# Will this change to a Trainium2 kernel pass its check?

The kernel runs 3 model parts in a row (gemma, jetmoe, whisper) on the 8 cores of one Trainium2 chip. It is written with Tile and Bass and kept as a source tree under src/, which a build step joins into one file. The check builds it, runs it in the instruction-level simulator with the race detector on, and compares the outputs with a reference. The source before the change passes.

## The change

~~~diff
--- a/src/gemma/mlp.py
+++ b/src/gemma/mlp.py
@@ -47,7 +47,7 @@
 def send_hidden(k, g, t, n):
     k.ex_hid.gather(k.hid[t, g][:], k.hid_mine[n % len(k.hid_mine)][:])
 ORDER = [(r, g, j) for some in (range(6), (6, 7)) for g in range(NG) for r in some for j in range(3)]
-SHARE_BEHIND, FINISH_BEHIND = 8, 44
+SHARE_BEHIND, FINISH_BEHIND = 8, 60
 def down(k, t):
     y = k.bank("y2", [P, COLS], turn=t)
     pairs = [(k.hid[t, g][:, r, j, :], k.w_down[9 * r + 3 * g + j]) for r, g, j in ORDER]
@@ -64,7 +64,7 @@
     y, zg = (tile[:].rearrange("p r c -> p (r c)") for tile in (k.y_all[t], k.zg_all))
     r = scale(k, t, "z")
     for cols in (slice(0, first), slice(first, D)):
-        k.nc.vector.scalar_tensor_tensor(
+        k.last_finished = k.nc.vector.scalar_tensor_tensor(
             out=y[:, cols], in0=zg[:, cols], scalar=r, in1=y[:, cols], op0=ALU.mult, op1=ALU.add
         )
         yield
--- a/src/gemma/order.py
+++ b/src/gemma/order.py
@@ -145,7 +145,6 @@
     k.zg_all = k.tile("wr", "zg_all", [P, N_CORES, COLS])
     k.row["z"], k.rows["z"] = (k.tile("wr", n, [P, P], F32) for n in ("row_z", "rows_z"))
     k.ex_out = Exchange(k.net, [tile[:] for tile in (*k.y_all, k.rows["z"], k.zg_all)], sends=9, lanes=9, stream="out")
-    send_residual(k, 3)
     products = [down(k, t) for t in range(NT)]
     run(products[0], 1)
     k.hidden_sent = next(products[0])
@@ -157,13 +156,15 @@
         if t == 1:
             k.ex_hid.settle()
             k.ex.settle()
-        else:
-            finish(k, t - 2)
+        if t == 2:
+            send_residual(k, 3)
+        if t == 3:
+            finish(k, 1)
             k.ex_out.release(k.x1)
         yield
         run(products[t], 1)
-        if t == 3:
-            finish(k, 2)
+        if t > 1:
+            finish(k, 2 * t - 4)
         run(products[t])
     yield
     share(k, 3, "z")
--- a/src/jetmoe/config.py
+++ b/src/jetmoe/config.py
@@ -35,7 +35,7 @@
     + [(16, 3, 12, 4), (19, 2, 12, 4), (21, 1, 12, 4)]
 )
 SPENT_FROM = len(DOWN) - RING
-RING_PARTS = (0, 2, 4, 6, RING, 2 * N_PIECES + len(DOWN))
+RING_PARTS = (0, 2, 4, RING, 2 * N_PIECES + len(DOWN))
 BESIDE = dict(dmas=4, flight=6)
 COMPLETE = (7, 11, 14, 14)
 SEND_BEHIND = COMPLETE[1]
--- a/src/jetmoe/order.py
+++ b/src/jetmoe/order.py
@@ -59,29 +59,28 @@
     between()
     transpose_half(k, b, 1, "scalar")
     gather_tile(k, b)
-def third_tile(k):
+def last_tiles(k):
     sum_squares(k, 1)
     norm_scales(k, 0)
     gather_tile(k, 2)
-    sum_squares(k, 2)
+    transpose_half(k, 2, 0, "vector")
+    transpose_half(k, 2, 1, "scalar")
+    gather_tile(k, 3)
+    for b in (2, 3):
+        sum_squares(k, b)
     for h in range(2):
-        transpose_half(k, 2, h, "vector")
-    shared_products(k, 0)
-    k.hs_first = shared_activate(k, 0)
-def last_tile(k):
-    sum_squares(k, 3)
-    transpose_half(k, 3, 1, "vector")
-    gather_tile(k, 3)
-    transpose_half(k, 3, 0, "vector")
+        transpose_half(k, 3, h, "vector")
     norm_scales(k, 1)
 def connect(k):
     remote = [k.hs_all[:], k.sx[0:OWN, :], k.x_next[:], *(tile[:] for tile in k.y_recv)]
     k.ex = Exchange(k.net, remote, sends=3 + len(BATCHES) + 2, lanes=len(BATCHES) + 1)
 def before_routed(k):
+    shared_products(k, 0)
+    hs = [shared_activate(k, 0)]
+    shared_products(k, 1)
     slot_scales_prepare(k)
-    shared_products(k, 1)
     slot_scales(k)
-    hs = [k.hs_first, shared_activate(k, 1)]
+    hs.append(shared_activate(k, 1))
     evacuate_gathered(k, (ND - 1,))
     shared_products(k, 2)
     shared_turn(k, 0, hs[0])
--- a/src/jetmoe/shared.py
+++ b/src/jetmoe/shared.py
@@ -2,13 +2,13 @@
 from src.common.evacuate import copy
 from src.common.matmul import accumulate, turn
 from src.jetmoe.config import DSL, FSA, FSB, FSJ, FSL, N_BANKS, ND, OWN, STRIDE, TB
+def shared_bank(k, b):
+    return k.ps[(0, N_BANKS - 1)[b % 2]]
 def shared_products(k, b):
-    bank = (0, N_BANKS - 1)[b % 2]
-    k.shared_ps = k.ps[bank] if b else k.bank(bank, [P, 512])
-    out = k.shared_ps[:, 0 : 2 * FSL].rearrange("p (n f) -> p n f", n=2)
+    out = shared_bank(k, b)[:, 0 : 2 * FSL].rearrange("p (n f) -> p n f", n=2)
     accumulate(k.nc, out, [(k.xT[:, j, ts(b, P)], k.ws[:, :, j, :]) for j in range(ND)])
 def shared_activate(k, b, p=None):
-    nc, bank = k.nc, k.shared_ps
+    nc, bank = k.nc, shared_bank(k, b)
     rs = k.rstd[:, b : b + 1]
     def by_block(ap):
         return ap.rearrange("p (i j) -> p j i", j=FSJ)
--- a/src/schedule.py
+++ b/src/schedule.py
@@ -27,21 +27,20 @@
     jetmoe.receive(j, gemma.handed(g))
     for t in range(3):
         run(tail, 1)
-        if t:
-            jetmoe.load_routed(j, t)
+        if t == 0:
+            jetmoe.load_routed(j, 1)
         jetmoe.route(j, t)
     run(tail, 1)
     jetmoe.tile_ahead(j, 0, between=lambda: run(tail, 1))
     jetmoe.tile_ahead(j, 1)
     run(tail, 1)
-    jetmoe.third_tile(j)
-    jetmoe.last_tile(j)
+    jetmoe.load_routed(j, 2, after=g.last_finished)
+    jetmoe.last_tiles(j)
     run(tail)
     jetmoe.connect(j)
-    jetmoe.load_routed(j, 3, after=j.last_turned)
     for t in range(4):
         gemma.store(g, t)
-    jetmoe.load_routed(j, 4)
+    jetmoe.load_routed(j, 3)
 def jetmoe_to_whisper(j, w):
     head, tail = whisper.prepare(w), jetmoe.combine(j)
     run(head, 1)
~~~

## Review

The change moves sends, finish(0), weight loads and the shared-expert products, and drops the bank call in shared_products. In src/jetmoe/order.py, which steps does the change reorder?

~~~text
$ cat -n src/jetmoe/order.py | sed -n '1,80p'
1	from src.common.arena import Space
2	from src.common.base import ACTF, N_CORES
3	from src.common.exchange import Exchange
4	from src.common.handover import Handed
5	from src.common.matmul import make_zeros
6	from src.common.plan import JETMOE
7	from src.common.program import Layer
8	from src.jetmoe.combine import collect, copy_sums, finish_sums, hand_on, send_rows, start_sums, store
9	from src.jetmoe.config import BATCHES, BLOCKS_BEFORE, D, E, ND, OWN, TB
10	from src.jetmoe.dispatch import (
11	    evacuate_gathered, gather_tile, norm_scales, slot_scales, slot_scales_prepare, sum_squares, transpose_half,
12	)
13	from src.jetmoe.down import down_section
14	from src.jetmoe.fallback import overflow_counts, overflow_flag, overflow_limits, recompute_dense
15	from src.jetmoe.loads import keep_own_rows, load_routed, load_shared, load_small
16	from src.jetmoe.owners import (
17	    load_slots_in_use, load_window_starts, owned_mask, owned_positions, owner_totals, weigh_rows, weigh_turn,
18	    window_starts,
19	)
20	from src.jetmoe.plan import place_tiles
21	from src.jetmoe.route import make_constants, pick_mine, route_counts, route_positions, routing_products
22	from src.jetmoe.routed import gate_section, up_section, up_start_section
23	from src.jetmoe.shared import shared_activate, shared_gather_send, shared_products, shared_rows_exchange, shared_turn
24	class Jetmoe(Layer):
25	    def __init__(self, program):
26	        super().__init__(program, "jetmoe", Space(program.arena, "jetmoe", JETMOE, {}))
27	def begin(k):
28	    place_tiles(k)
29	    load_small(k)
30	    make_constants(k)
31	def prefetch(k, after):
32	    load_shared(k, after)
33	    load_routed(k, 0)
34	    k.nc.scalar.preload_act_table(ACTF.Silu)
35	    make_zeros(k, "late")
36	def receive(k, handed):
37	    k.x, k.x_rows = handed.columns(D), handed.rows[:, 0:D]
38	def route(k, step):
39	    if step == 0:
40	        route_counts(k)
41	        owned_mask(k)
42	        owner_totals(k)
43	        overflow_limits(k)
44	    elif step == 1:
45	        routing_products(k)
46	        route_positions(k)
47	        window_starts(k)
48	        overflow_counts(k)
49	        owned_positions(k)
50	        pick_mine(k)
51	        weigh_rows(k)
52	    else:
53	        sum_squares(k, 0)
54	        overflow_flag(k)
55	        weigh_turn(k)
56	        load_slots_in_use(k)
57	def tile_ahead(k, b, between=lambda: None):
58	    transpose_half(k, b, 0, "vector")
59	    between()
60	    transpose_half(k, b, 1, "scalar")
61	    gather_tile(k, b)
62	def third_tile(k):
63	    sum_squares(k, 1)
64	    norm_scales(k, 0)
65	    gather_tile(k, 2)
66	    sum_squares(k, 2)
67	    for h in range(2):
68	        transpose_half(k, 2, h, "vector")
69	    shared_products(k, 0)
70	    k.hs_first = shared_activate(k, 0)
71	def last_tile(k):
72	    sum_squares(k, 3)
73	    transpose_half(k, 3, 1, "vector")
74	    gather_tile(k, 3)
75	    transpose_half(k, 3, 0, "vector")
76	    norm_scales(k, 1)
77	def connect(k):
78	    remote = [k.hs_all[:], k.sx[0:OWN, :], k.x_next[:], *(tile[:] for tile in k.y_recv)]
79	    k.ex = Exchange(k.net, remote, sends=3 + len(BATCHES) + 2, lanes=len(BATCHES) + 1)
80	def before_routed(k):
~~~

In src/gemma/order.py, in what order do the last sections run, and where do sends, settles and releases of ex_out stand?

~~~text
$ cat -n src/gemma/order.py | sed -n '96,175p'
96	    mlp_input(k, 1)
97	    load_gate_up(k, 1, k.last_x1T)
98	    keep_warm(k, 4, 5)
99	    residual(k, 2)
100	    share(k, 1, "x")
101	def first_group(k):
102	    k.free("hid0", "hid1", "hid2", "hid3")
103	    k.hid = {(t, g): k.tile(f"hid{t}", f"hid{t}{g}", [P, N_CORES, 3, P]) for t in range(NT) for g in range(NG)}
104	    s = [mlp_scale(k, t) for t in range(NT)]
105	    u = [gate_up(k, 0, t, t) for t in range(NT)]
106	    run(u[0], 1)
107	    share(k, 2, "x")
108	    mlp_input(k, 2)
109	    run(u[0], 1)
110	    residual(k, 3)
111	    play((u[0], 1), (s[0], 1))
112	    share(k, 3, "x")
113	    mlp_input(k, 3)
114	    play((u[1], 1), s[0], u[0], (u[1], 1), (s[1], 1), (u[1], 1), s[1], u[1], (u[2], 3), (s[2], 1))
115	    k.ex.settle()
116	    k.ex_hid = Exchange(k.net, [tile[:] for tile in k.hid.values()], sends=12, lanes=5, stream="hid")
117	    load_gate_up(k, 2, None)
118	    k.free("wo")
119	    load_down(k, [("wo", 8)])
120	    send_hidden(k, 0, 0, 0)
121	    send_hidden(k, 0, 1, 1)
122	    play((u[3], 1), s[2], u[2])
123	    send_hidden(k, 0, 2, 2)
124	    play((u[3], 1), (s[3], 1), (u[3], 1), s[3], u[3])
125	    send_hidden(k, 0, 3, 3)
126	    k.free("w0")
127	    load_down(k, [("w0", 21)])
128	def other_groups(k):
129	    for n in range(NT, NG * NT):
130	        g, t = divmod(n, NT)
131	        if n >= len(k.hid_mine):
132	            k.ex_hid.release(k.hid_mine[n % len(k.hid_mine)])
133	        gate_up_pipeline(k, g, t, n)
134	        send_hidden(k, g, t, n)
135	        if n == 7:
136	            k.free("w1")
137	            load_down(k, [("w1", 7)])
138	            yield
139	def output(k, first):
140	    k.free("w2", "wr")
141	    k.y_mine = [k.tile("w2", f"y_mine{t}", [P, COLS]) for t in range(NT)]
142	    k.y_all = [k.tile("w2", f"y{t}", [P, N_CORES, COLS], at=GEMMA_Y[0] - GEMMA["w2"][0] + t * 2 * D) for t in range(NT)]
143	    k.zg = [k.tile("wr", f"zg{t}", [P, COLS], F32) for t in range(2)]
144	    k.zg += [k.tile("wr", "zg2", [P, COLS], F32, at=0), k.tile("wr", "zg3", [P, COLS])]
145	    k.zg_all = k.tile("wr", "zg_all", [P, N_CORES, COLS])
146	    k.row["z"], k.rows["z"] = (k.tile("wr", n, [P, P], F32) for n in ("row_z", "rows_z"))
147	    k.ex_out = Exchange(k.net, [tile[:] for tile in (*k.y_all, k.rows["z"], k.zg_all)], sends=9, lanes=9, stream="out")
148	    send_residual(k, 3)
149	    products = [down(k, t) for t in range(NT)]
150	    run(products[0], 1)
151	    k.hidden_sent = next(products[0])
152	    yield
153	    run(products[0])
154	    for t in (1, 2, 3):
155	        run(products[t], 1)
156	        share(k, t - 1, "z")
157	        if t == 1:
158	            k.ex_hid.settle()
159	            k.ex.settle()
160	        else:
161	            finish(k, t - 2)
162	            k.ex_out.release(k.x1)
163	        yield
164	        run(products[t], 1)
165	        if t == 3:
166	            finish(k, 2)
167	        run(products[t])
168	    yield
169	    share(k, 3, "z")
170	    send_unscaled(k, 3)
171	    yield
172	    yield from finish_here(k, 3, first)
173	    k.ex_out.settle()
174	def handed(k):
175	    return Handed([tile[:].rearrange("p r c -> p (r c)") for tile in k.y_all], k.out)
~~~

The output section sends residual 3 before the down products, finishes tiles 0 and 1 before the yield of rounds 2 and 3, and settles at its end. How does Exchange count sends and lanes?

~~~text
$ cat -n src/common/exchange.py | sed -n '1,80p'
1	import concourse.bass as bass
2	from concourse.kernels.custom_comms import collective
3	from src.common.base import ALL, ALU
4	from src.common.peers import Peers
5	RING = 51
6	EVERY_ENGINE = 16
7	class Net:
8	    def __init__(self, tc):
9	        self.tc, self.nc, self.peers, self.opened = tc, tc.nc, Peers(tc), 0
10	    def block(self, buffers, slots, stream):
11	        n = slots if self.opened else RING
12	        self.opened += 1
13	        return self.tc.collective(replica_groups=ALL, shared_outs=list(buffers), sems=n, stream=stream)
14	class Exchange:
15	    def __init__(self, net, buffers, sends, lanes, stream=None, tally=False):
16	        self.tc, self.nc, self.peers = net.tc, net.nc, net.peers
17	        self.block = net.block(buffers, sends + lanes, stream)
18	        self.cc = self.block.__enter__()
19	        slots = list(self.cc.sems)[-(sends + lanes) :]
20	        self.arrivals, self.lanes, self.tally = slots[:sends], slots[sends:], tally
21	        self.unread = []
22	        self.to_root = []
23	    def _lane(self, wanted=True):
24	        if not wanted:
25	            return None
26	        lane = self.lanes.pop(0)
27	        self.lanes.append(lane)
28	        while not self.tally and any(u[0] is lane for u in self.unread):
29	            self._settle_oldest()
30	        return lane
31	    def _close(self):
32	        if self.block is not None:
33	            self.block.__exit__(None, None, None)
34	            self.block = None
35	    def _sent(self, lane, count, sources):
36	        self._close()
37	        if lane is not None:
38	            self.unread.append((lane, count, sources))
39	    @property
40	    def last_send(self):
41	        return self.cc.last_trigger
42	    def everyone(self, dst, src, announce=True, lane=True, **pattern):
43	        arrived, lane = self.arrivals.pop(0), self._lane(lane)
44	        how = {} if lane is None else {"local_sem": lane}
45	        inc = self.cc.remote_dma_broadcast_einops(dst, src, remote_sem=arrived, **how, **pattern)
46	        self._sent(lane, self.nc.gpsimd.remote_dma_broadcast_local_sem_inc, [src])
47	        if announce:
48	            self.announce((arrived, inc, [dst]))
49	        return arrived, inc, [dst]
50	    def scatter(self, dst, src, pattern, **how):
51	        return self.everyone(dst, src, rearrange=pattern, **how)
52	    def gather(self, dst, src):
53	        free = " ".join("abcd"[: len(src.shape) - 1])
54	        return self.everyone(dst, src, repeat=f"R p {free} -> S p R {free}")
55	    def announce(self, arrival):
56	        sem, inc, buffers = arrival
57	        self.cc.wait_inc(sem, inc, acquire=buffers)
58	    def _transfer(self, to, mask, pieces, arrived):
59	        pieces = [([src], [bass.Dst(dst, rid=to.rid, pnc=to.pnc, write_sem=arrived.sem)]) for dst, src in pieces]
60	        return bass.RemoteDMATransfer(dma_engine_mask=mask, pieces=pieces, alu_op=bass.HOSTGEN_ALU_COPY)
61	    def pair(self, moves):
62	        arrived, lane = self.arrivals.pop(0), self._lane()
63	        share = EVERY_ENGINE // len(moves(0))
64	        for arm, rank in self.peers.arms():
65	            transfers = []
66	            for n, (flip, pieces) in enumerate(moves(rank % 2)):
67	                to, mask = self.peers.reach(arm, rank ^ flip)
68	                mine = sum(1 << e for e in range(n * share, (n + 1) * share))
69	                assert mask & mine == mine, (arm.logical, mask)
70	                transfers.append(self._transfer(to, mine, pieces, arrived))
71	            self.cc.remote_dma_fused(transfers, local_sem=lane)
72	        every = [piece for parity in range(2) for _, pieces in moves(parity) for piece in pieces]
73	        self._sent(lane, EVERY_ENGINE, [src for _, src in every])
74	        self.announce((arrived, EVERY_ENGINE, [dst for dst, _ in every]))
75	    def root(self, pieces, buffers, lane=True, settle=False, own=False):
76	        arrived, lane = self.arrivals.pop(0), self._lane(lane)
77	        if lane is not None:
78	            self.to_root.append((lane, [src for _, src in pieces(0)]))
79	        for arm, rank in self.peers.arms():
80	            to, mask = self.peers.reach(arm, 0)
~~~

In src/gemma/mlp.py, where do down, send_residual, finish and finish_here read and write, and which tensors do they share?

~~~text
$ cat -n src/gemma/mlp.py | sed -n '1,72p'
1	from src.common.base import ACTF, ALU, P, ts
2	from src.common.matmul import accumulate, accumulate_in_parts
3	from src.gemma.config import COLS, D, KD, NG
4	from src.gemma.norm import add_residual, scale, weigh
5	def operands(k, name, g, t, j):
6	    f = P * (3 * g + j)
7	    main = [(k.w_main[name, g][j][:, kk, :], k.h_main[t][:, kk, :]) for kk in range(KD - 2)]
8	    return main + [(k.w_rest[name][:, i, f : f + P], k.h_rest[t][:, i, :]) for i in range(2)]
9	def gate_up(k, g, t, n):
10	    nc = k.nc
11	    names = ("w_gate", "w_up")
12	    ps = {name: k.bank(name, [P, 3, P], turn=n) for name in names}
13	    for j in range(3):
14	        for name in names:
15	            accumulate(nc, ps[name][:, j, :], operands(k, name, g, t, j))
16	        yield
17	    gate, gelu, up = k.gate, k.gelu[n % 2], k.up[n % 2]
18	    r2 = k.r2[:, t : t + 1, :].to_broadcast([P, 3, P])
19	    nc.vector.tensor_tensor(out=gate[:], in0=ps["w_gate"][:], in1=r2, op=ALU.mult)
20	    nc.scalar.activation(out=gelu[:], in_=gate[:], func=ACTF.Gelu_apprx_tanh)
21	    nc.vector.tensor_tensor(out=up[:], in0=ps["w_up"][:], in1=r2, op=ALU.mult)
22	    h = k.hid_mine[n % len(k.hid_mine)]
23	    nc.vector.tensor_tensor(out=h[:], in0=gelu[:], in1=up[:], op=ALU.mult)
24	def gate_up_pipeline(k, g, t, n):
25	    nc, names = k.nc, ("w_gate", "w_up")
26	    ps = {name: k.bank(name + "_piped", [P, 3, P], turn=n) for name in names}
27	    gate, gelu, up, h = k.gate, k.gelu[n % 2], k.up[n % 2], k.hid_mine[n % len(k.hid_mine)]
28	    pe, dve, act = range(3)
29	    read = [*(k.w_all[name, g] for name in names), *k.w_rest.values(), k.h_main[t], k.h_rest[t]]
30	    r2 = k.r2[:, t : t + 1, :].to_broadcast([P, 3, P])
31	    with k.sections.counted(f"gate_up{n}", "step", 3) as s:
32	        multiplied = []
33	        for name in names:
34	            for j in range(3):
35	                last = accumulate(nc, ps[name][:, j, :], operands(k, name, g, t, j))
36	            multiplied.append(s.mark(last, pe, read if multiplied else ()))
37	        s.wait(nc.vector, multiplied[0])
38	        scaled_gate = nc.vector.tensor_tensor(out=gate[:], in0=ps["w_gate"][:], in1=r2, op=ALU.mult)
39	        s.wait(nc.scalar, s.mark(scaled_gate, dve, [ps["w_gate"]]))
40	        activation = nc.scalar.activation(out=gelu[:], in_=gate[:], func=ACTF.Gelu_apprx_tanh)
41	        activated = s.mark(activation, act, [gate])
42	        s.wait(nc.vector, multiplied[1])
43	        scaled_up = nc.vector.tensor_tensor(out=up[:], in0=ps["w_up"][:], in1=r2, op=ALU.mult)
44	        s.wait(nc.vector, activated, s.mark(scaled_up, dve, [ps["w_up"], k.r2]))
45	        hidden = nc.vector.tensor_tensor(out=h[:], in0=gelu[:], in1=up[:], op=ALU.mult)
46	        s.mark(hidden, dve, [gelu, up, h])
47	def send_hidden(k, g, t, n):
48	    k.ex_hid.gather(k.hid[t, g][:], k.hid_mine[n % len(k.hid_mine)][:])
49	ORDER = [(r, g, j) for some in (range(6), (6, 7)) for g in range(NG) for r in some for j in range(3)]
50	SHARE_BEHIND, FINISH_BEHIND = 8, 44
51	def down(k, t):
52	    y = k.bank("y2", [P, COLS], turn=t)
53	    pairs = [(k.hid[t, g][:, r, j, :], k.w_down[9 * r + 3 * g + j]) for r, g, j in ORDER]
54	    yield from accumulate_in_parts(k.nc, y[:], pairs, (SHARE_BEHIND, FINISH_BEHIND))
55	    weigh(k, t, "z", y[:], k.g_m2[:], k.zg[t][:])
56	def finish(k, t):
57	    add_residual(k, t, "z", k.y_mine[t][:], k.zg[t][:], k.x1[:, t, :])
58	    k.ex_out.gather(k.y_all[t][:], k.y_mine[t][:])
59	def send_residual(k, t):
60	    k.ex_out.gather(k.y_all[t][:], k.x1[:, t, :])
61	def send_unscaled(k, t):
62	    k.ex_out.gather(k.zg_all[:], k.zg[t][:])
63	def finish_here(k, t, first):
64	    y, zg = (tile[:].rearrange("p r c -> p (r c)") for tile in (k.y_all[t], k.zg_all))
65	    r = scale(k, t, "z")
66	    for cols in (slice(0, first), slice(first, D)):
67	        k.nc.vector.scalar_tensor_tensor(
68	            out=y[:, cols], in0=zg[:, cols], scalar=r, in1=y[:, cols], op0=ALU.mult, op1=ALU.add
69	        )
70	        yield
71	def store(k, t):
72	    k.stream.store([(k.out[ts(t, P), :], k.y_all[t][:].rearrange("p r c -> p (r c)"))])
~~~

In src/jetmoe/dispatch.py, which banks and tiles do transpose_half, gather_tile, sum_squares and norm_scales touch?

~~~text
$ cat -n src/jetmoe/dispatch.py | sed -n '1,56p'
1	from src.common.base import ALU, BF16, F32, P, ts
2	from src.common.evacuate import copy, scaled_blocks, split_in_two
3	from src.common.matmul import accumulate, turn
4	from src.common.norms import rsqrt_by_power, square_sum
5	from src.jetmoe.config import CAP, D, EPS, ND, PER_BANK, STRIDE, TB
6	def sum_squares(k, b):
7	    if b == 0:
8	        k.ssq = k.tile("early", "ssq", [P, TB], F32)
9	    square_sum(k.nc, k.junk[:], k.x[b][:], k.ssq[:, b : b + 1])
10	def norm_scales(k, u):
11	    if u == 0:
12	        k.mean_square, k.rstd = (k.tile("keep", n, [P, TB], F32) for n in ("mean_square", "rstd"))
13	    two = ts(u, TB // 2)
14	    k.nc.gpsimd.tensor_scalar(k.mean_square[:, two], k.ssq[:, two], 1.0 / D, EPS, ALU.mult, ALU.add)
15	    rsqrt_by_power(k.nc, k.rstd[:, two], k.mean_square[:, two], k.const)
16	def x_blocks(k, b):
17	    return k.x[b][:].rearrange("p (q j) -> p j q", j=ND)
18	def transpose_half(k, b, h, engine):
19	    js, place = ts(h, ND // 2), k.bank((0, 7)[h], [P, ND // 2, P], BF16)
20	    blocks = x_blocks(k, b)[:, js, :]
21	    k.last_turned = turn(
22	        k.nc, [place[:, j, :] for j in range(ND // 2)], [blocks[:, j, :] for j in range(ND // 2)], k.const.ident
23	    )
24	    scaled_blocks(k.nc, engine, k.xT[:, js, ts(b, P)], place[:], k.gT[:, js])
25	def gather_place(k, j):
26	    bank = k.ps[1 + j // PER_BANK]
27	    o = (j % PER_BANK) * STRIDE
28	    return bank[:, o : o + CAP]
29	def gather_tile(k, b):
30	    nc = k.nc
31	    for j in range(ND):
32	        nc.tensor.matmul(
33	            gather_place(k, j), x_blocks(k, b)[:, j, :], k.pick[:, b, :],
34	            start=b == 0 and j % PER_BANK == 0, stop=b == TB - 1, skip_group_check=True,
35	        )
36	def slot_scales_prepare(k):
37	    nc = k.nc
38	    hi = k.tile("keep", "rs_hi", [P, TB])
39	    lo = k.tile("keep", "rs_lo", [P, TB])
40	    split_in_two(nc, hi[:], lo[:], k.rstd[:])
41	    k.rs_wide = k.tile("late", "rs_wide", [P, 2, TB, P])
42	    for n, part in enumerate((hi, lo)):
43	        nc.vector.tensor_copy(k.rs_wide[:, n], part[:].rearrange("p (b o) -> p b o", o=1).to_broadcast([P, TB, P]))
44	def slot_scales(k):
45	    nc, out = k.nc, k.ps[6][:, 2 * STRIDE : 2 * STRIDE + CAP]
46	    accumulate(nc, out, [(k.rs_wide[:, n // TB, n % TB, :], k.pick[:, n % TB, :]) for n in range(2 * TB)])
47	    k.slot_rstd = k.tile("keep", "slot_rstd", [P, CAP], F32)
48	    copy(nc, "vector", k.slot_rstd[:], out)
49	def evacuate_gathered(k, js, signal=None):
50	    nc = k.nc
51	    for j in js:
52	        done = nc.vector.scalar_tensor_tensor(
53	            k.hT[:, j, :], gather_place(k, j), k.gT[:, j : j + 1], k.slot_rstd[:], ALU.mult, ALU.mult
54	        )
55	        if signal is not None:
56	            done.then_inc(signal, 1)
~~~

The change replaces the k.bank call of shared_products(k, 0) by k.ps[0]. In src/jetmoe/plan.py, how is k.ps made?

~~~text
$ cat -n src/jetmoe/plan.py | sed -n '1,46p'
1	from functools import partial
2	from src.common.base import F32, N_CORES, P
3	from src.common.sections import Signals
4	from src.common.stream import Ring
5	from src.jetmoe.config import (
6	    batch_width, BATCHES, CAP, D, DSL, E, FSJ, FSL, N_BANKS, N_GROUPS, ND, NEXT_D, NF, OWN, PIECE, RING, STRIDE, T,
7	    TB,
8	)
9	KEEP_JUNK = 16384
10	def place_tiles(k):
11	    lay, batches = partial(k.space.lay, k), range(len(BATCHES))
12	    lay("xT", xT=[P, ND, T])
13	    lay("ws", ws=[P, 2, ND, FSL])
14	    k.free("xT", "ws")
15	    lay("x", F32, sg=[P, NF, CAP])
16	    k.free("x")
17	    lay("x", y=[P, TB, D])
18	    lay("xT", hid=[P, NF, CAP], yw=[P, ND, 2, N_CORES, 16])
19	    k.y_send = [k.tile("ws", f"y_send{i}", [P, 2, batch_width(i)]) for i in batches]
20	    lay("rows", hT=[P, ND, CAP], hsT=[P, 2, T], hs_last=[P, FSL])
21	    lay("keep", sx=[P, D])
22	    lay("keep", F32, sg_s=[P, FSL], sg_last=[P, FSL])
23	    lay("keep", hs=(2, [P, FSL]), s_send=[P, TB, DSL], wsd=[P, FSJ, DSL])
24	    k.junk = k.tile("keep", "junk", [P, D], at=KEEP_JUNK)
25	    lay("early", gates=[P, TB, E])
26	    k.ring = Ring(k.tc, [k.tile("ring", f"ring{i}", [P, PIECE]) for i in range(RING)])
27	    lay("hs_all", hs_all=[P, FSJ, T])
28	    lay("next", x_next=[P, NEXT_D])
29	    k.y_recv = [k.tile("recv", f"y_recv{i}", [P, 2, batch_width(i)]) for i in batches]
30	    k.mine = [k.tile("mine", f"mine{i}", [OWN, batch_width(i)]) for i in batches]
31	    k.ps = [k.bank(i, [P, 512]) for i in range(N_BANKS)]
32	    k.pipe, k.sums = Pipeline(k), {}
33	def block_place(bank, slot):
34	    return bank[:, slot * STRIDE : slot * STRIDE + CAP]
35	def bank_view(bank, n, at=0, width=CAP):
36	    return bank[:, 0 : n * STRIDE].rearrange("p (a s) -> p a s", s=STRIDE)[:, :, at : at + width]
37	class Pipeline(Signals):
38	    def __init__(self, k):
39	        super().__init__()
40	        alloc = k.tc.alloc_semaphore
41	        for name in ("blocks", "gated", "upped", "filled", "taken"):
42	            setattr(self, name, alloc(name))
43	        for name in ("full", "cut", "turned"):
44	            setattr(self, name, [alloc(f"{name}{g}") for g in range(N_GROUPS)])
45	        steps = k.sections.listed("step", 5 + N_GROUPS)
46	        self.started, self.tile3, self.summed, self.sent, self.spent, *self.rows = steps
~~~

Line 31 of src/jetmoe/plan.py makes k.ps with one k.bank call per bank, within place_tiles. In src/common/arena.py, how does bank place a PSUM tile, and how are SBUF regions freed?

~~~text
$ cat -n src/common/arena.py | sed -n '1,54p'
1	from src.common.base import BF16, BYTES, F32, product
2	SBUF_BYTES = 212992
3	N_BANKS = 8
4	BANK_BYTES = 2048
5	def rounded(n, to=32):
6	    return (n + to - 1) // to * to
7	def overlap(a, b):
8	    return a[0] < b[0] + b[1] and b[0] < a[0] + a[1]
9	def check_apart(one, other):
10	    shared = [(a, b) for a in one for b in other if overlap(a, b)]
11	    assert not shared, shared
12	class Arena:
13	    def __init__(self, sbuf, psum):
14	        self.sbuf, self.psum, self.count = sbuf, psum, 0
15	    def place(self, name, shape, dtype, at):
16	        size = product(shape[1:]) * BYTES[dtype]
17	        assert 0 <= at and at + size <= SBUF_BYTES and at % 32 == 0, (name, at, size)
18	        return self.sbuf.tile(list(shape), dtype, name=name, offset=at)
19	    def bank(self, name, shape, dtype, bank):
20	        size = product(shape[1:]) * BYTES[dtype]
21	        assert bank * BANK_BYTES + size <= N_BANKS * BANK_BYTES, (name, bank, size)
22	        self.count += 1
23	        return self.psum.tile(list(shape), dtype, name=f"{name}_{self.count}", offset=bank * BANK_BYTES)
24	class Space:
25	    def __init__(self, arena, layer, regions, banks):
26	        self.arena, self.layer, self.regions, self.banks = arena, layer, regions, banks
27	        ranges = sorted(regions.values())
28	        for n, one in enumerate(ranges):
29	            check_apart([one], ranges[n + 1 :])
30	        assert sum(ranges[-1]) <= SBUF_BYTES, (layer, ranges[-1])
31	        self.used = dict.fromkeys(regions, 0)
32	    def tile(self, region, name, shape, dtype=BF16, at=None):
33	        first, size = self.regions[region]
34	        need = rounded(product(shape[1:]) * BYTES[dtype])
35	        if at is None:
36	            at = self.used[region]
37	            self.used[region] += need
38	        assert at + need <= size, (self.layer, region, name, at, need, size)
39	        return self.arena.place(f"{self.layer}_{name}", shape, dtype, first + at)
40	    def lay(self, owner, region, dtype=BF16, **shapes):
41	        for name, shape in shapes.items():
42	            if isinstance(shape, tuple):
43	                tiles = [self.tile(region, f"{name}{i}", shape[1], dtype) for i in range(shape[0])]
44	            else:
45	                tiles = self.tile(region, name, shape, dtype)
46	            setattr(owner, name, tiles)
47	    def free(self, *regions):
48	        for region in regions:
49	            self.used[region] = 0
50	    def bank(self, role, shape, dtype=F32, turn=0):
51	        banks = role if isinstance(role, int) else self.banks[role]
52	        if not isinstance(banks, int):
53	            banks = banks[turn % len(banks)]
54	        return self.arena.bank(f"{self.layer}_{role}", shape, dtype, banks)
~~~

Lines 19 to 23 and 50 to 54 of src/common/arena.py place every bank as a tile at a fixed PSUM offset, with a new tile per k.bank. Which lines in docs/ describe a tile placed at an offset over another live tile, its release and its waits?

~~~text
$ grep -rnE 'offset=|older tile|earlier tile|released|overlapping tile|manual_schedule|same bytes' docs
(library or docs, not printed)
~~~

The grep pointed to docs/trainium-docs/programming-models/02-tile.md, lines 48 to 62, where overlapping offsets are allowed and the first write of a tile waits. Exactly when does a tile there lose its bytes?

~~~text
$ cat -n docs/trainium-docs/programming-models/02-tile.md | sed -n '44,74p'
(library or docs, not printed)
~~~

Lines 48 to 63 of 02-tile.md showed that the first write of an SBUF or PSUM tile placed with offset= waits for the last use of tiles written earlier on its bytes, so the place of k.ps[0]'s first write among the transposition tiles of bank 0 (half 0, dispatch.py line 19) matters. In src/common/matmul.py, what does accumulate_in_parts yield at parts 8 and 60?

~~~text
$ cat -n src/common/matmul.py | sed -n '1,45p'
1	from src.common.base import BF16, P
2	from src.common.evacuate import copy
3	def accumulate(nc, out, pairs, start=True, stop=True, raises=None, **how):
4	    pairs = list(pairs)
5	    for n, (lhsT, rhs) in enumerate(pairs):
6	        last = nc.tensor.matmul(out, lhsT, rhs, start=start and n == 0, stop=stop and n == len(pairs) - 1, **how)
7	        if raises is not None:
8	            raises[0].signal(last, *(raises[1] if n == len(pairs) - 1 else ()))
9	    return last
10	def accumulate_in_parts(nc, out, pairs, cuts):
11	    pairs, last = list(pairs), None
12	    for n, (lhsT, rhs) in enumerate(pairs):
13	        if n in cuts:
14	            yield last
15	        last = nc.tensor.matmul(out, lhsT, rhs, start=n == 0, stop=n == len(pairs) - 1)
16	def multiply_used(nc, out, lhsT, rhs, register, whole, **how):
17	    if not whole:
18	        out, rhs = out.shape_from_register(register), rhs.shape_from_register(register)
19	    return nc.tensor.matmul(out, lhsT, rhs, skip_group_check=True, **how)
20	def turn(nc, outs, blocks, ident, raises=None):
21	    for n, (out, block) in enumerate(zip(outs, blocks)):
22	        rows = block.shape[0]
23	        last = nc.tensor.transpose(out, block, ident[0:rows, 0:rows])
24	        if raises is not None:
25	            raises[0].signal(last, *(raises[1] if n == len(outs) - 1 else ()))
26	    return last
27	def multiply_out(k, engine, out, role, pairs, turns=0):
28	    ps = k.bank(role, list(out.shape), turn=turns)
29	    last = accumulate(k.nc, ps[:], pairs)
30	    copy(k.nc, engine, out, ps[:])
31	    return last
32	def turn_out(k, engine, out, role, blocks, turns=0):
33	    ps = k.bank(role, list(out.shape), BF16, turn=turns)
34	    turn(k.nc, [ps[:, n, :] for n in range(len(blocks))], blocks, k.const.ident)
35	    copy(k.nc, engine, out, ps[:])
36	def spread_row(nc, out, row, const):
37	    return nc.tensor.matmul(out, const.ones[0:1, 0 : out.shape[0]], row, start=True, stop=True)
38	def make_zeros(k, region, columns=512):
39	    k.zeros = k.tile(region, "zeros", [P, columns])
40	    k.nc.vector.memset(k.zeros[:], 0.0)
41	def keep_warm(k, n, bank):
42	    columns = k.zeros.shape[1]
43	    ps = k.bank(bank, [P, columns])
44	    for _ in range(n):
45	        k.nc.tensor.matmul(ps[:], k.zeros[:, 0:P], k.zeros[:], start=True, stop=True)
~~~

Lines 10 to 15 of src/common/matmul.py yield before pair n for n in cuts, so the cuts 8 and 60 still give two yields in 72 pairs (ORDER: 6*3*3 + 2*3*3). Lines 143 to 144 of src/gemma/order.py place zg2 at offset 0, the bytes of zg0, whose read in finish(0) still precedes run(products[2]) in the change. In src/common/plan.py, which banks hold y2, row_z and sum_z?

~~~text
$ cat -n src/common/plan.py | sed -n '1,70p'
1	from src.common.arena import check_apart
2	CONST = (210688, 2304)
3	GEMMA = {
4	    "h2": (0, 18432),
5	    "hid0": (18432, 18432),
6	    "hid1": (36864, 18432),
7	    "hid2": (55296, 18432),
8	    "hid3": (73728, 18432),
9	    "wo": (92160, 9216),
10	    "wr": (101376, 9216),
11	    "w0": (110592, 24576),
12	    "w1": (135168, 24576),
13	    "w2": (159744, 24576),
14	    "keep": (184320, 26368),
15	}
16	GEMMA_Y = (162176, 18432)
17	JETMOE = {
18	    "ring": (0, 90112),
19	    "hs_all": (90112, 11264),
20	    "mine": (106496, 4096),
21	    "xT": (110592, 16384),
22	    "recv": (126976, 8192),
23	    "rows": (135168, 8064),
24	    "ws": (143232, 11264),
25	    "early": (154496, 5248),
26	    "x": (162176, 18432),
27	    "late": (180608, 3712),
28	    "keep": (184320, 23808),
29	    "next": (208128, 2560),
30	}
31	DENSE = {"w": (110592, 24576), "hid": (143232, 11264), "x": (188416, 19712)}
32	WHISPER = {
33	    "remote": (0, 32768),
34	    "first": (32768, 57344),
35	    "memT": (90112, 16384),
36	    "late": (106496, 28672),
37	    "early": (135168, 8064),
38	    "wide": (143232, 18944),
39	    "work": (180608, 27520),
40	    "x": (208128, 2560),
41	}
42	GEMMA_BANKS = {
43	    "xT": (0, 1, 6), "rot": 7, "k": 2, "v": 3, "q": (4, 5),
44	    "scores": 6, "turned": 1, "mix": 7,
45	    "gain": (7, 2), "y": (2, 3), "row_y": 1, "row_x": 1, "sum_y": 0, "sum_x": 6, "x1T": 0, "r2": 6,
46	    "w_gate": (4, 2), "w_up": (5, 3),
47	    "w_gate_piped": (0, 2, 4), "w_up_piped": (1, 3, 5),
48	    "y2": (6, 5), "row_z": (0, 0, 0, 1), "sum_z": (7, 7, 7, 0),
49	}
50	DOWN_BANKS = ((0, 3), (3, 3), (6, 3), (9, 3), (12, 2), (14, 2))
51	CUT_BANKS = ({"vector": 0, "scalar": 1}, {"vector": 2, "scalar": 3}, {"vector": 4}, {"scalar": 5})
52	TURN_BANKS = ((6, 7), (6, 7), (0, 1), (4, 5))
53	SUM_BANKS = ({"vector": 2, "scalar": 3}, {"vector": 6, "scalar": 7}, {"vector": 6}, {"scalar": 7})
54	WHISPER_BANKS = {
55	    "b_qkv": 2, "columns": 5,
56	    "x_own": 3, "hT": (7, 5), "qk": 6, "v": 7, "qk_turned": 5, "qkc_turned": 7,
57	    "self_scores": (6, 5, 7), "self_P": 6, "self_mix": 5,
58	    "project": (5, 6), "gram": 7,
59	    "memT": (0, 1),
60	    "cq_rows": 0, "cq_gb": 5, "cq": 7, "cq_turned": 7, "cqc": 5,
61	    "scores": (0, 3), "P": (0, 1, 3, 4), "norm": 0, "mix": 2, "mix_c": 5,
62	    "up_gb": 4, "x2_turned": 7, "up": (0, 1, 2, 3, 4), "ln3": 6, "down": (7, 5, 0), "reduce": 4,
63	}
64	KV_BANKS = [2, 3, 4]
65	KV_BANKS_BESIDE_SCORES = [6, 7]
66	check_apart([JETMOE[r] for r in ("ws", "early", "late")], [GEMMA[r] for r in ("hid0", "h2", "wo")])
67	check_apart([WHISPER[r] for r in ("first", "memT", "early")], [JETMOE[r] for r in ("mine", "recv", "ws", "keep")])
68	check_apart([WHISPER[r] for r in ("remote", "first", "memT", "early")], DENSE.values())
69	check_apart([JETMOE["x"], JETMOE["next"]], [*DENSE.values(), *(WHISPER[r] for r in WHISPER if r != "x")])
70	assert GEMMA_Y == JETMOE["x"] and JETMOE["next"] == WHISPER["x"]
~~~

src/common/plan.py places sum_z of tile 3 in bank 0, row_z of tile 3 in bank 1. In src/common/exchange.py lines 80 to 107, what do release and settle wait for, now that x1 is released once after finish(1)?

~~~text
$ cat -n src/common/exchange.py | sed -n '80,107p'
80	            to, mask = self.peers.reach(arm, 0)
81	            if rank or own:
82	                how = {} if lane is None else {"local_sem": lane}
83	                self.cc.remote_dma_fused([self._transfer(to, mask, pieces(rank), arrived)], **how)
84	                for read, sources in self.to_root if settle else ():
85	                    self.cc.wait_inc(
86	                        read, mask.bit_count(), acquire_for_writing=sources, block_collective=True
87	                    )
88	            if not rank:
89	                increments = self.peers.root_increments + own * mask.bit_count()
90	                self.cc.wait_inc(arrived, increments, acquire=list(buffers))
91	        self._close()
92	        if settle:
93	            self.to_root = []
94	    def _settle_oldest(self):
95	        lane, count, sources = self.unread.pop(0)
96	        self.cc.wait_inc(lane, count, acquire_for_writing=sources, block_collective=True)
97	    def release(self, tile):
98	        while any(src.tensor.name == tile[:].tensor.name for u in self.unread for src in u[2]):
99	            self._settle_oldest()
100	    def settle(self):
101	        if self.tally and self.unread:
102	            sources = [src for u in self.unread for src in u[2]]
103	            self.unread = [(self.unread[0][0], sum(u[1] for u in self.unread), sources)]
104	        while self.unread:
105	            self._settle_oldest()
106	def sum_over_cores(tc, part, total):
107	    collective(tc, "AllReduce", ALU.add, ALL, ins=[part], outs=[total])
~~~

Exchange.release pops the oldest sends up to the last one with x1 as source, so one call after finish(1) settles shares 0 and 1 and the residual. The out collective now stays open from its creation to share(0); that point stays open.

## Verdict

1. The change moves send_residual(3), finish(0), the x1 release, ring loads and shared products, and makes k.ps[0] serve product 0.
2. Bank 0: formerly k.bank(0) came before tile 3's transpositions. Now shared_products(0) follows last_tiles and run(tail), so transpositions (dispatch.py 19) and sum_z of tile 3 (common/plan.py 48) precede ps[0]'s first write. Tile's first-write wait (02-tile.md 48) orders them; no cycle is visible. Activation 0 precedes product 2 on ps[0].
3. zg2 lies on zg0 (gemma/order.py 144): finish(0) still precedes the rest of product 2, hence its weigh. Cuts 8 and 60 still yield twice in 72 pairs.
4. x1: release after finish(1) pops every send through the residual (exchange.py 97-99).
5. Sends change order alike on every core; nine sends and nine lanes remain.
6. Open: the out collective now stays open until share(0). Its entry rules were not read; a refusal weighs most but is unlikely. Likely passes.

Forecast: passes.

## The check

~~~text
tile_stack_gemma_jetmoe_whisper.py: 50 modules, 3038 lines
Relative error of output 0 in the simulator: 7.891e-03
Relative error of output 1 in the simulator: 8.938e-03
Relative error of output 2 in the simulator: 1.001e-02
1 passed
~~~

## What the pass rests on

The check passed with relative errors of 7.891e-03, 8.938e-03 and 1.001e-02 for outputs 0 to 2. The safety of the moved finish(0) rests on its place before the rest of product 2. How do those lines of src/gemma/order.py now stand?

~~~text
$ cat -n src/gemma/order.py | sed -n '139,177p'
139	def output(k, first):
140	    k.free("w2", "wr")
141	    k.y_mine = [k.tile("w2", f"y_mine{t}", [P, COLS]) for t in range(NT)]
142	    k.y_all = [k.tile("w2", f"y{t}", [P, N_CORES, COLS], at=GEMMA_Y[0] - GEMMA["w2"][0] + t * 2 * D) for t in range(NT)]
143	    k.zg = [k.tile("wr", f"zg{t}", [P, COLS], F32) for t in range(2)]
144	    k.zg += [k.tile("wr", "zg2", [P, COLS], F32, at=0), k.tile("wr", "zg3", [P, COLS])]
145	    k.zg_all = k.tile("wr", "zg_all", [P, N_CORES, COLS])
146	    k.row["z"], k.rows["z"] = (k.tile("wr", n, [P, P], F32) for n in ("row_z", "rows_z"))
147	    k.ex_out = Exchange(k.net, [tile[:] for tile in (*k.y_all, k.rows["z"], k.zg_all)], sends=9, lanes=9, stream="out")
148	    products = [down(k, t) for t in range(NT)]
149	    run(products[0], 1)
150	    k.hidden_sent = next(products[0])
151	    yield
152	    run(products[0])
153	    for t in (1, 2, 3):
154	        run(products[t], 1)
155	        share(k, t - 1, "z")
156	        if t == 1:
157	            k.ex_hid.settle()
158	            k.ex.settle()
159	        if t == 2:
160	            send_residual(k, 3)
161	        if t == 3:
162	            finish(k, 1)
163	            k.ex_out.release(k.x1)
164	        yield
165	        run(products[t], 1)
166	        if t > 1:
167	            finish(k, 2 * t - 4)
168	        run(products[t])
169	    yield
170	    share(k, 3, "z")
171	    send_unscaled(k, 3)
172	    yield
173	    yield from finish_here(k, 3, first)
174	    k.ex_out.settle()
175	def handed(k):
176	    return Handed([tile[:].rearrange("p r c -> p (r c)") for tile in k.y_all], k.out)
~~~

Lines 165 to 168 place finish(0) between the second and third parts of product 2, and line 144 puts zg2 on the bytes of zg0. This patch swaps the two steps. Does the kernel still build and pass once weigh of tile 2 is written ahead of finish(0)?

The place of finish(0) before run(products[2]) guards zg0: finish(0) reads it on the vector engine, and the last part of product 2 ends with weigh, which writes zg2 at offset 0 of wr, the bytes of zg0. After the swap the write of zg2 stands ahead of the last read of zg0 on the same in-order vector engine, while Tile makes that write wait for that read. The two wait on each other, so the build should likely stop with a deadlock from Tile's scheduler.

~~~diff
--- a/src/gemma/order.py
+++ b/src/gemma/order.py
@@ -163,9 +163,9 @@
             k.ex_out.release(k.x1)
         yield
         run(products[t], 1)
+        run(products[t])
         if t > 1:
             finish(k, 2 * t - 4)
-        run(products[t])
     yield
     share(k, 3, "z")
     send_unscaled(k, 3)
~~~

Deadlock at the build: Tile's scheduler likely reports that the write of zg2 waits for a tile slot that zg0 holds until finish(0), which stands behind it on the vector engine.

~~~text
tile_stack_gemma_jetmoe_whisper.py: 50 modules, 3038 lines
E   concourse.bass_interp.DeadlockException: Deadlock detected!
E   Tile jetmoe_ring9_2903 (needed by I-11751, InstRemoteWaitInc from src/common/sections.py:27) is waiting for a slot of tag 'offset=73728 bytes=8192 bufs=1 align_bytes=32' of pool 'sbuf' (bufs=1); live tiles on the bytes of that tag's free slots: gemma_hid30_1676, gemma_hid31_1677.
E   Tile gemma_zg2_3485 (needed by I-3862, InstTensorTensor from src/gemma/norm.py:27) is waiting for a slot of tag 'offset=101376 bytes=1152 bufs=1 align_bytes=32' of pool 'sbuf' (bufs=1); all of that tag's slots are held by gemma_zg0_3483.
E   Tile gemma_sum_z_113_3884 (needed by I-3885, InstMatmult from src/common/norms.py:31) is waiting for a slot of tag 'offset=14336 bytes=2048 bufs=1 align_bytes=32' of pool 'psum' (bufs=1); all of that tag's slots are held by gemma_sum_z_110_3863.
E   If the tiles on a line above must be live at the same time, raise bufs= for their tag or give some of them another tag.
E   If tiles on the same bytes must be live at the same time, give one of them other bytes, for example with offset= or a larger ring window.
Core 0 deadlocked waiting for tile slot jetmoe_ring9_2903 (space=SB, bytes=1048576, tag=Some("offset=73728 bytes=8192 bufs=1 align_bytes=32_sbuf_95")) in I-11751
Core 0 deadlocked waiting for tile slot gemma_zg2_3485 (space=SB, bytes=147456, tag=Some("offset=101376 bytes=1152 bufs=1 align_bytes=32_sbuf_95")) in I-3862
Core 0 deadlocked waiting for tile slot gemma_sum_z_113_3884 (space=PSUM, bytes=262144, tag=Some("offset=14336 bytes=2048 bufs=1 align_bytes=32_psum_98")) in I-3885
(cores stuck: [0]; every core's waits and its program are in check.log)
1 failed
~~~

## Why

In src/gemma/order.py, line 144 places zg2 at offset 0 of wr, where zg0 starts. Finish(0) reads zg0 (src/gemma/mlp.py, line 57), and the weigh that ends product 2 writes zg2 (line 55). The change moves finish(0) later but still ahead of the last part of product 2, and passed. With the two swapped, Tile's scheduler stopped the build: zg2, needed by the instruction at src/gemma/norm.py line 27, waited for a slot held by zg0, whose read was written behind it. The swap also moved finish(2), and the report names ring9 and a sum_z tile as waiting too. The runs do not isolate the change's other moves. In these runs, the build held with finish(0) written before zg2's first write, and deadlocked with it written after.

Read before the verdict: src/jetmoe/order.py:1-80, src/gemma/order.py:96-175, src/common/exchange.py:1-80, src/gemma/mlp.py:1-72, src/jetmoe/dispatch.py:1-56, src/jetmoe/plan.py:1-46, src/common/arena.py:1-54, docs/trainium-docs/programming-models/02-tile.md:44-74, src/common/matmul.py:1-45, src/common/plan.py:1-70, src/common/exchange.py:80-107.
